# Will this change to a Trainium2 kernel pass its check?

The kernel runs 3 model parts in a row (pythia1b, helium, granmoe) on the 8 cores of one Trainium2 chip. It is written with Tile and Bass and kept as a source tree under src/, which a build step joins into one file. The check builds it, runs it in the instruction-level simulator with the race detector on, and compares the outputs with a reference. The source before the change passes.

## The change

~~~diff
--- a/src/common/consts.py
+++ b/src/common/consts.py
@@ -9,7 +9,6 @@
     ("ident", "const", 1856, (P, P), BF16, "front", "final"),
     ("ones", "const", 2112, (P, P), BF16, "front", "final"),
     ("causal", "const", 2368, (P, P), BF16, "front", "final"),
-    ("turn", "const", 2624, (64, 64), BF16, "front", "final"),
     ("eps", "const", 2752, (P, 1), F32, "front", "final"),
     ("eps_ln", "const", 2784, (P, 1), F32, "front", "final"),
 ]
@@ -25,7 +24,4 @@
     k.settle("pool", pool.memset(a["causal"], 0.0))
     causal = a["causal"]
     pool.affine_select(out=causal, in_=causal, pattern=[[-1, P]], base=0, channel_multiplier=1, compare_op=OPS.is_ge, fill=MASKED)
-    k.settle("pool", pool.memset(a["turn"], 0.0))
-    k.settle("pool", diagonal(k, a["turn"], 32, -1.0))
-    k.settle("pool", diagonal(k, a["turn"], -32, 1.0))
 
--- a/src/common/vectors.py
+++ b/src/common/vectors.py
@@ -74,6 +74,8 @@
         made = k.done("dve", k.dve.transpose(by_token, k.a["trig_raw"][:, which]))
         yield
     k.hold(k.dve, made)
-    k.tables_made = k.done("dve", k.dve.tensor_copy(k.a["rope_tab"][32:], k.a["rope_tab"][:32]))
+    for which, sign in enumerate((1.0, -1.0)):
+        copied = k.dve.tensor_scalar(k.a["rope_tab"][32:, which, :], k.a["rope_tab"][:32, which, :], sign, None, ALU.mult)
+    k.tables_made = k.done("dve", copied)
     yield
 
--- a/src/pythia1b/load.py
+++ b/src/pythia1b/load.py
@@ -6,8 +6,8 @@
     return [(f"x{n}_{part}", k.a["x"][:, n, cols], x[:, n, cols]) for n in range(3)]
 def projections(k):
     loads = []
-    for half in range(2):
-        for name in ("w_v", "w_q", "w_k"):
+    for name in ("w_v", "w_q", "w_k"):
+        for half in range(2):
             loads.append((f"{name}{half}", k.a[name][:, half, :], rows_by_block(k.ins["pythia1b_" + name], 2, LANES)[:, half, :]))
     return loads
 def up(k):
--- a/src/pythia1b/project.py
+++ b/src/pythia1b/project.py
@@ -2,7 +2,7 @@
 from src.common.shapes import OWN, P, T, TILES, by_tile
 from src.pythia1b.config import LANES, ROWS
 from src.pythia1b.plan import B_K, B_Q
-Q_BANK, K_BANK = 2, 4
+Q_BANK, K_BANK = 4, 6
 def values(k, d):
     w = by_tile(k.a["w_v"], LANES)
     if d == 0:
@@ -12,29 +12,35 @@
     pair, single = k.a.f32(0, P, 2, OWN), k.a.f32(1, P, OWN)
     for n in range(ROWS):
         out = pair[:, n, :] if n < 2 else single
-        k.v_last = k.pe.matmul(out, k.a["h_a"][:, d, n * P : (n + 1) * P], w[:, d, :], start=d == 0 and n != 1, stop=d == TILES - 1, skip_group_check=True)
-def channels(k, name, d, bank):
+        last = k.pe.matmul(out, k.a["h_a"][:, d, n * P : (n + 1) * P], w[:, d, :], start=d == 0 and n != 1, stop=d == TILES - 1, skip_group_check=True)
+    return last
+def channels(k, name, bank):
     w = by_tile(k.a[name], LANES)
-    k.hold(k.pe, k.loaded[f"{name}{d // 8}"])
     for e in range(2):
-        if d == 0:
-            k.bank(bank + e)
-        last = k.pe.matmul(k.a.f32(bank + e, P, T), w[:, d, e * P : (e + 1) * P], k.a["h_a"][:, d, :], start=d == 0, stop=d == TILES - 1)
-    return last
-def evacuate(k):
-    k.q_made, k.k_made = [None] * 2, [None] * 2
-    k.hold(k.act, k.q_filled, k.biases_made)
-    k.hold(k.dve, k.k_filled, k.biases_made)
-    for e in range(2):
-        bias = k.a["bias"][:, B_Q + e : B_Q + e + 1]
-        k.q_made[e] = k.done("act", k.act.activation(k.a["q_t"][:, e, :], k.a.f32(Q_BANK + e, P, T), ACT.Identity, bias=bias, scale=1.0))
-        k.release(Q_BANK + e, k.q_made[e])
-        bias = k.a["bias"][:, B_K + e : B_K + e + 1]
-        k.k_made[e] = k.done("dve", k.dve.tensor_scalar(k.a["k_t"][:, e, :], k.a.f32(K_BANK + e, P, T), bias, None, ALU.add))
-        k.release(K_BANK + e, k.k_made[e])
-    k.hold(k.act, k.v_filled)
+        k.bank(bank + e)
+    for d in range(TILES):
+        k.hold(k.pe, k.loaded[f"{name}{d // 8}"])
+        for e in range(2):
+            last = k.pe.matmul(k.a.f32(bank + e, P, T), w[:, d, e * P : (e + 1) * P], k.a["h_a"][:, d, :], start=d == 0, stop=d == TILES - 1)
+    return k.done("pe", last)
+def keep_values(k, filled):
+    k.hold(k.act, filled)
     k.act.copy(k.a["v_r"][:, 0:2, :], k.a.f32(0, P, 2, OWN))
     k.v_ready = k.done("act", k.act.copy(k.a["v_r"][:, 2, :], k.a.f32(1, P, OWN)))
     k.release(0, k.v_ready)
     k.release(1, k.v_ready)
+def keep_query(k, filled):
+    k.q_made = [None] * 2
+    k.hold(k.act, filled, k.biases_made)
+    for e in range(2):
+        bias, out = k.a["bias"][:, B_Q + e : B_Q + e + 1], k.a.f32(Q_BANK + e, P, T)
+        k.q_made[e] = k.done("act", k.act.activation(k.a["q_t"][:, e, :], out, ACT.Identity, bias=bias, scale=1.0))
+        k.release(Q_BANK + e, k.q_made[e])
+def keep_key(k, filled):
+    k.k_made = [None] * 2
+    k.hold(k.dve, filled, k.biases_made)
+    for e in range(2):
+        bias = k.a["bias"][:, B_K + e : B_K + e + 1]
+        k.k_made[e] = k.done("dve", k.dve.tensor_scalar(k.a["k_t"][:, e, :], k.a.f32(K_BANK + e, P, T), bias, None, ALU.add))
+        k.release(K_BANK + e, k.k_made[e])
 
--- a/src/pythia1b/prompt.py
+++ b/src/pythia1b/prompt.py
@@ -2,54 +2,50 @@
 from src.common.kit import take
 from src.common.warm import warm
 from src.pythia1b import attend, mlp, norm, project, rope, spread
-UP_BANKS = (6, 6, 7, 7, 0, 2, 3, 0)
+UP_BANKS = (2, 2, 3, 3, 0, 6, 7, 0)
 def front(k):
     k.h_a_ready, k.h_m_ready, k.hid_ready, k.turned = [None] * 16, [None] * 16, {}, []
     k.act.preload_act_table_set("natural_log_exp_and_others")
     norm.emit(k)
-    filled = [None] * 2
     warm(k, 58)
-    spread_row(k, 0, filled)
-    gains = vectors.turn_gains(k, 3)
+    spread_row(k, 0)
+    vectors.turn_gains(k, 1)
     warm(k, 6)
-    biases = vectors.turn_biases(k, 2)
-    vectors.keep_gains(k, 3, gains)
-    vectors.keep_biases(k, 2, biases)
-    warm(k, 14)
-    spread_row(k, 1, filled)
-    warm(k, 8)
-    spread_row(k, 2, filled)
-    warm(k, 9)
-    return filled
-def spread_row(k, n, filled):
-    for pair in range(2):
-        filled[pair] = spread.transpose(k, n, pair)
+    turned = vectors.turn_biases(k, 1)
+    vectors.keep_gains(k, 1, turned)
+    vectors.keep_biases(k, 1, turned)
+    warm(k, 16)
+    spread_row(k, 1)
+    warm(k, 4)
+    return spread_row(k, 2)
+def spread_row(k, n):
+    return [spread.transpose(k, n, pair) for pair in range(spread.EARLY)]
 def projections(k, filled):
     tables = vectors.turn_tables(k)
+    for pair in range(spread.EARLY):
+        spread.for_attention(k, pair, filled[pair], "act" if pair == 1 else "dve")
+    for pair in range(spread.EARLY):
+        spread.for_mlp(k, pair)
     for pair in range(8):
-        spread.evacuate(k, pair, filled[pair])
-        if pair > 1:
-            take(tables, 1)
+        if pair in (4, 5):
+            rows = [spread.transpose(k, n, pair + 2) for n in range(3)]
+            spread.for_attention(k, pair + 2, rows[-1], "dve")
+            spread.for_mlp(k, pair + 2)
         for d in (2 * pair, 2 * pair + 1):
-            project.values(k, d)
-            if d == 15:
-                k.v_filled = k.done("pe", k.v_last)
-            last = project.channels(k, "w_q", d, project.Q_BANK)
-            if d == 15:
-                k.q_filled = k.done("pe", last)
-            last = project.channels(k, "w_k", d, project.K_BANK)
-        if pair < 6:
-            filled.append([spread.transpose(k, n, pair + 2) for n in spread.ROW_ORDER][-1])
-    k.k_filled = k.done("pe", last)
-    project.evacuate(k)
+            last = project.values(k, d)
+    v_filled = k.done("pe", last)
+    take(tables)
+    q_filled = project.channels(k, "w_q", project.Q_BANK)
+    project.keep_values(k, v_filled)
+    project.keep_query(k, q_filled)
+    k.turned.append(rope.turn(k, "q_t", k.q_made[0]))
+    k.k_filled = project.channels(k, "w_k", project.K_BANK)
+    project.keep_key(k, k.k_filled)
 def attention_and_up(k):
     def up(f):
         filled[f] = mlp.up(k, f, 1, UP_BANKS[f])
-    filled, slow = {}, mlp.up_slowly(k, 1, (6, 7))
-    take(slow, 2)
-    swapped = [rope.swap(k, name, bank, made[0]) for name, bank, made in (("q_t", 2, k.q_made), ("k_t", 3, k.k_made))]
-    for name, bank, mark in (("q_t", 2, swapped[0]), ("k_t", 3, swapped[1])):
-        k.turned.append(rope.turn(k, name, bank, mark))
+    filled, slow = {}, mlp.up_slowly(k, 1, (2, 3))
+    k.turned.append(rope.turn(k, "k_t", k.k_made[0]))
     take(slow)
     filled |= dict.fromkeys(range(4), k.now("pe"))
     banks = (4, 5, 1)
@@ -63,9 +59,9 @@
     up(6)
     for f in range(7):
         mlp.gelu(k, f, 1, UP_BANKS[f], filled[f], f % 2 if f < 4 else 0)
-    copied = [attend.transpose(k, m, (1, 6, 7)[m], divided[-1]) for m in range(3)]
+    copied = [attend.transpose(k, m, (1, 2, 3)[m], divided[-1]) for m in range(3)]
     up(7)
     for e in range(2):
-        attend.mix(k, e, 2 + e, copied[-1])
+        attend.mix(k, e, 4 + e, copied[-1])
     mlp.gelu(k, 7, 1, UP_BANKS[7], filled[7])
 
--- a/src/pythia1b/rope.py
+++ b/src/pythia1b/rope.py
@@ -1,15 +1,10 @@
 from src.common.kit import ALU
-from src.common.shapes import T
-def swap(k, name, bank, ready):
-    k.bank(bank)
-    k.hold(k.pe, ready)
-    return k.done("pe", k.pe.matmul(k.a.f32(bank, 64, T), k.a["turn"], k.a[name][0:64, 0, :], start=True, stop=True))
-def turn(k, name, bank, swapped):
+def turn(k, name, made):
     tab, tmp, v = k.a["rope_tab"], k.a["rope_tmp"], k.a[name][0:64, 0, :]
-    k.hold(k.dve, swapped, k.tables_made, k.now("dve"))
+    k.hold(k.dve, made, k.tables_made, k.now("dve"))
     k.dve.tensor_tensor(tmp[:, 0, :], v, tab[:, 0, :], ALU.mult)
-    read = k.done("dve", k.dve.tensor_tensor(tmp[:, 1, :], k.a.f32(bank, 64, T), tab[:, 1, :], ALU.mult))
-    k.release(bank, read)
-    k.hold(k.dve, read)
+    for here, there in ((slice(32, 64), slice(0, 32)), (slice(0, 32), slice(32, 64))):
+        last = k.dve.tensor_tensor(tmp[there, 1, :], v[here], tab[here, 1, :], ALU.mult)
+    k.settle("dve", last)
     return k.done("dve", k.dve.tensor_tensor(v, tmp[:, 0, :], tmp[:, 1, :], ALU.add))
 
--- a/src/pythia1b/second.py
+++ b/src/pythia1b/second.py
@@ -8,7 +8,7 @@
 KEY_BANKS = (0, 2, 3, 4)
 EARLY_TOKENS, LATE_TOKENS = slice(0, EARLY), slice(EARLY, HALF)
 def up_first_half(k):
-    for f, bank in enumerate((4, 5, 1, 6, 7, 0, 2, 3)):
+    for f, bank in enumerate((6, 7, 4, 5, 1, 0, 2, 3)):
         mlp.gelu(k, f, 0, bank, mlp.up(k, f, 0, bank))
     k.up_done = k.now("pe")
     for _ in prepare.fold_weights(k):
--- a/src/pythia1b/spread.py
+++ b/src/pythia1b/spread.py
@@ -2,24 +2,30 @@
 from src.common.shapes import P, T
 from src.pythia1b.config import LANES
 from src.pythia1b.plan import BIAS_A, BIAS_M, GAIN_A, GAIN_M
-ROW_ORDER = (0, 1, 2)
+EARLY = 6
 def bank_of(pair):
-    return 6 + pair % 2
+    return 2 + pair % EARLY
 def transpose(k, n, pair):
     k.hold(k.pe, k.normed[n])
-    if n == ROW_ORDER[0]:
+    if n == 0:
         k.bank(bank_of(pair))
     out = k.a.bf16(bank_of(pair), P, 2, T)
     x = k.a["x"][:, n, :].rearrange("p (i q j) -> p i j q", i=2, j=LANES)
     for d in (2 * pair, 2 * pair + 1):
         last = k.pe.transpose(out[:, d % 2, n * P : (n + 1) * P], x[:, d // LANES, d % LANES, :], k.a["ident"])
     return k.done("pe", last)
-def evacuate(k, pair, filled):
+def for_attention(k, pair, filled, engine):
     out, g = k.a.bf16(bank_of(pair), P, 2, T), k.a["gains"]
-    k.hold(k.dve, filled, k.gains_made)
+    k.hold(k.dve if engine == "dve" else k.act, filled, k.gains_made)
     for d in (2 * pair, 2 * pair + 1):
-        gain, bias = g[:, GAIN_A + d : GAIN_A + d + 1], g[:, BIAS_A + d : BIAS_A + d + 1]
-        k.h_a_ready[d] = k.done("dve", k.dve.tensor_scalar(k.a["h_a"][:, d, :], out[:, d % 2, :], gain, bias, ALU.mult, ALU.add))
+        gain, bias, h = g[:, GAIN_A + d : GAIN_A + d + 1], g[:, BIAS_A + d : BIAS_A + d + 1], k.a["h_a"][:, d, :]
+        if engine == "dve":
+            inst = k.dve.tensor_scalar(h, out[:, d % 2, :], gain, bias, ALU.mult, ALU.add)
+        else:
+            inst = k.act.activation(h, out[:, d % 2, :], ACT.Identity, bias=bias, scale=gain)
+        k.h_a_ready[d] = k.done(engine, inst)
+def for_mlp(k, pair):
+    out, g = k.a.bf16(bank_of(pair), P, 2, T), k.a["gains"]
     k.hold(k.act, k.h_a_ready[2 * pair + 1])
     for d in (2 * pair, 2 * pair + 1):
         gain, bias = g[:, GAIN_M + d : GAIN_M + d + 1], g[:, BIAS_M + d : BIAS_M + d + 1]
~~~

## Review

The change moves PSUM banks, drops the tile turn, changes rope and splits the evacuation. This look asks which banks turn_gains, turn_biases and turn_tables take in src/common/vectors.py, and when they release them.

~~~text
$ cat -n src/common/vectors.py | sed -n '1,78p'
1	from concourse import bass
2	from src.common.kit import ALU
3	from src.common.shapes import OWN, P, T
4	from src.pythia1b.plan import B_DOWN, B_K, B_O, B_OUT, B_Q, B_UP, B_V
5	GAINS = {"rows_8": (("g_a", 0), ("b_a", 2), ("g_m", 4), ("b_m", 6), ("b_up", 8))}
6	BIASES = {"rows_1": (("b_q", 0), ("b_k", 2)), "rows_2": (("b_v", 0), ("b_o", 1), ("b_down", 2))}
7	TOKENS = T // 32
8	LATER = {"rows_2": (("helium_g_m", 3), ("granmoe_g_a", 11))}
9	def _rows(k, groups):
10	    for to, rows in groups.items():
11	        tile = k.a[to]
12	        for name, first in rows:
13	            v = k.ins[name if "helium" in name or "granmoe" in name else "pythia1b_" + name].rearrange("(r c) -> r c", c=tile.shape[1])
14	            yield tile[first : first + v.shape[0], :], v
15	def load_gains(k):
16	    for group, rows in (("gains", GAINS), ("biases", BIASES)):
17	        for out, in_ in _rows(k, rows):
18	            k.small[group].mark(k.act.dma_start(out=out, in_=in_))
19	def load_small(k):
20	    for out, in_ in _rows(k, LATER):
21	        k.small["biases"].mark(k.sp.dma_start(out=out, in_=in_))
22	    for n, name in enumerate(("cos", "sin")):
23	        k.small["biases"].mark(k.sp.dma_start(out=k.a["row_trig"][:, n, :], in_=k.ins["granmoe_" + name][:, :]))
24	    for n, name in enumerate(("cos", "sin")):
25	        v = k.ins["pythia1b_" + name].rearrange("(p j) e -> p j e", j=TOKENS)
26	        k.small["trig"].mark(k.sp.dma_start(out=k.a["trig_raw"][:, n], in_=v))
27	def load_own(k):
28	    rank = k.sp.partition_id()
29	    k.is_root = rank < 1
30	    own = k.ins["pythia1b_x"][:, bass.ds(rank * OWN, OWN)].rearrange("(n p) d -> p n d", p=P)
31	    k.small["rest"].mark(k.sp.dma_start(out=k.a["x_own"], in_=own))
32	def _transposed(k, name, lanes, out):
33	    rows = k.a[name].shape[0]
34	    source = k.a[name].rearrange("r (q j) -> r j q", j=lanes)
35	    for j in range(lanes):
36	        last = k.pe.transpose(out[:, j, :rows], source[:, j, :], k.a["ident"][:rows, :rows])
37	    return last
38	def _turned(k, bank):
39	    flat = k.a.bf16(bank, P, 128)
40	    return flat[:, :80].rearrange("p (j r) -> p j r", j=8), flat[:, 80:112].rearrange("p (j r) -> p j r", j=2), flat[:, 112:116]
41	def turn_gains(k, bank):
42	    k.bank(bank)
43	    k.hold(k.pe, k.small["gains"].now())
44	    return k.done("pe", _transposed(k, "rows_8", 8, _turned(k, bank)[0]))
45	def keep_gains(k, bank, turned):
46	    ln = _turned(k, bank)[0]
47	    k.hold(k.act, turned)
48	    k.gains_made = k.done("act", k.act.copy(k.a["gains"][:, :64].rearrange("p (r j) -> p j r", j=8), ln[:, :, :8]))
49	    k.release(bank, k.done("act", k.act.copy(k.a["bias"][:, B_UP : B_UP + 8], ln[:, :, 8])))
50	def turn_biases(k, bank):
51	    k.bank(bank)
52	    k.hold(k.pe, k.small["biases"].now())
53	    _, pairs, single = _turned(k, bank)
54	    _transposed(k, "rows_2", 2, pairs)
55	    k.pe.transpose(single, k.a["rows_1"], k.a["ident"][:4, :4])
56	    return k.done("pe", k.pe.matmul(_trig_row(k, bank), k.a["ones"][:1, :], k.a["row_trig"], start=True, stop=True))
57	def _trig_row(k, bank):
58	    return k.a.f32(bank, P, 128)[:, 64:].rearrange("p (w e) -> p w e", w=2)
59	def keep_biases(k, bank, turned):
60	    _, pairs, single = _turned(k, bank)
61	    bias = k.a["bias"]
62	    k.hold(k.act, turned)
63	    k.act.copy(k.a["g_trig"], _trig_row(k, bank))
64	    k.act.copy(bias[:, B_Q : B_K + 2], single)
65	    k.act.copy(bias[:, B_V : B_DOWN + 2].rearrange("p (r j) -> p j r", j=2), pairs[:, :, :3])
66	    k.biases_made = k.done("act", k.act.copy(k.a["gains"][:, 64:].rearrange("p (r j) -> p j r", j=2), pairs[:, :, 3:15]))
67	    k.release(bank, k.biases_made)
68	    k.hold(k.pool, k.biases_made)
69	    k.done("pool", k.pool.tensor_tensor(bias[:, B_OUT:], bias[:, B_O:B_DOWN], bias[:, B_DOWN : B_DOWN + 2], ALU.add))
70	def turn_tables(k):
71	    k.hold(k.dve, k.small["trig"].now())
72	    for which in range(2):
73	        by_token = k.a["rope_tab"][:32, which, :].rearrange("e (p j) -> e j p", j=TOKENS)
74	        made = k.done("dve", k.dve.transpose(by_token, k.a["trig_raw"][:, which]))
75	        yield
76	    k.hold(k.dve, made)
77	    k.tables_made = k.done("dve", k.dve.tensor_copy(k.a["rope_tab"][32:], k.a["rope_tab"][:32]))
78	    yield
~~~

This look asks what the tail of the old evacuate in src/pythia1b/spread.py does, since the changed for_mlp keeps that tail.

~~~text
$ cat -n src/pythia1b/spread.py | sed -n '1,27p'
1	from src.common.kit import ACT, ALU
2	from src.common.shapes import P, T
3	from src.pythia1b.config import LANES
4	from src.pythia1b.plan import BIAS_A, BIAS_M, GAIN_A, GAIN_M
5	ROW_ORDER = (0, 1, 2)
6	def bank_of(pair):
7	    return 6 + pair % 2
8	def transpose(k, n, pair):
9	    k.hold(k.pe, k.normed[n])
10	    if n == ROW_ORDER[0]:
11	        k.bank(bank_of(pair))
12	    out = k.a.bf16(bank_of(pair), P, 2, T)
13	    x = k.a["x"][:, n, :].rearrange("p (i q j) -> p i j q", i=2, j=LANES)
14	    for d in (2 * pair, 2 * pair + 1):
15	        last = k.pe.transpose(out[:, d % 2, n * P : (n + 1) * P], x[:, d // LANES, d % LANES, :], k.a["ident"])
16	    return k.done("pe", last)
17	def evacuate(k, pair, filled):
18	    out, g = k.a.bf16(bank_of(pair), P, 2, T), k.a["gains"]
19	    k.hold(k.dve, filled, k.gains_made)
20	    for d in (2 * pair, 2 * pair + 1):
21	        gain, bias = g[:, GAIN_A + d : GAIN_A + d + 1], g[:, BIAS_A + d : BIAS_A + d + 1]
22	        k.h_a_ready[d] = k.done("dve", k.dve.tensor_scalar(k.a["h_a"][:, d, :], out[:, d % 2, :], gain, bias, ALU.mult, ALU.add))
23	    k.hold(k.act, k.h_a_ready[2 * pair + 1])
24	    for d in (2 * pair, 2 * pair + 1):
25	        gain, bias = g[:, GAIN_M + d : GAIN_M + d + 1], g[:, BIAS_M + d : BIAS_M + d + 1]
26	        k.h_m_ready[d] = k.done("act", k.act.activation(k.a["h_m"][:, d, :], out[:, d % 2, :], ACT.Identity, bias=bias, scale=gain))
27	    k.release(bank_of(pair), k.h_m_ready[2 * pair + 1])
~~~

This look asks where src/pythia1b/plan.py places x, h_a, h_m, rope_tab, rope_tmp, q_t and the weights and from which stage to which stage each lives.

~~~text
$ cat -n src/pythia1b/plan.py | sed -n '1,57p'
1	from src.common.arena import BF16, F32
2	from src.common.shapes import EARLY, HALF, LATE, OWN, P, T, TILES
3	BUFFERS = [
4	    ("x", "w1", 0, (P, 3, 2048), BF16, "front", "front"),
5	    ("w_v", "w1", 12288, (P, 2, 2048), BF16, "front", "qk"),
6	    ("w_q", "w1", 20480, (P, 2, 2048), BF16, "front", "qk"),
7	    ("w_k", "w1", 28672, (P, 2, 2048), BF16, "front", "qk"),
8	    ("h_a", "w1", 36864, (P, TILES, T), BF16, "front", "qk"),
9	    ("h_m", "w1", 49280, (P, TILES, T), BF16, "front", "up"),
10	    ("w_up", "w2", 0, (P, 2, 8192), BF16, "front", "up"),
11	    ("w_o", "w3", 0, (P, 2, 2048), BF16, "front", "decode"),
12	    ("w_down", "w3", 8192, (P, 8, 2048), BF16, "front", "decode"),
13	    ("hid_b", "act", 0, (P, 8, HALF), BF16, "attend", "down_b"),
14	    ("hid_a", "act", 3072, (P, 8, HALF), BF16, "up", "decode"),
15	    ("q_t", "act", 6144, (P, 2, T), BF16, "qk", "attend"),
16	    ("k_t", "act", 7680, (P, 2, T), BF16, "qk", "attend"),
17	    ("trig_raw", "act", 9216, (32, 2, T // 32, 32), BF16, "front", "qk"),
18	    ("junk", "act", 12288, (P, 2048), BF16, "front", "front"),
19	    ("v_r", "act", 13824, (P, 3, OWN), BF16, "qk", "attend"),
20	    ("probs", "act", 11520, (P, 3, T), BF16, "attend", "attend"),
21	    ("probs_t", "act", 9216, (P, 3, T), BF16, "attend", "attend"),
22	    ("mix_t", "act", 15360, (P, 2, T), BF16, "attend", "decode"),
23	    ("rope_tab", "act", 16896, (64, 2, T), BF16, "front", "attend"),
24	    ("rope_tmp", "act", 18432, (64, 2, T), F32, "attend", "attend"),
25	    ("x_own", "act", 66176, (P, 3, OWN), BF16, "front", "decode"),
26	    ("send_b", "act", 21504, (P, TILES, HALF), BF16, "down_b", "down_a"),
27	    ("recv_b0", "act", 27648, (P, 8, HALF), BF16, "front", "down_a"),
28	    ("recv_b1", "act", 30720, (P, 8, HALF), BF16, "front", "down_a"),
29	    ("recv_y0", "act", 6144, (P, 8, HALF), BF16, "down_b", "gate_up"),
30	    ("recv_y1", "act", 9216, (P, 8, HALF), BF16, "down_b", "gate_up"),
31	    ("send_early", "w1", 56832, (P, TILES, EARLY), BF16, "down_b", "hdown"),
32	    ("recv_early", "act", 16896, (P, 8, 2 * EARLY), BF16, "down_b", "hdown"),
33	    ("send_late", "w1", 26624, (P, TILES, LATE), BF16, "hdown", "decode"),
34	    ("recv_late", "w1", 42496, (P, 8, 2 * LATE), BF16, "hdown", "decode"),
35	    ("own_b", "const", 4096, (P, 2, HALF), BF16, "down_b", "decode"),
36	    ("own_early", "const", 4864, (P, 2, EARLY), BF16, "hdown", "decode"),
37	    ("fold_tmp", "act", 12288, (P, 2, 2 * EARLY), F32, "down_b", "decode"),
38	    ("piece_b", "act", 67712, (96, 2, OWN), BF16, "down_a", "hdown"),
39	    ("piece_early", "w1", 37376, (P, OWN), BF16, "hdown", "decode"),
40	    ("rows_b", "act", 36864, (96, 2, 2048), BF16, "down_a", "gate_up"),
41	    ("rows_early", "w1", 28672, (P, 2048), BF16, "hdown", "final"),
42	    ("rows_late", "w1", 32768, (LATE, 2048), BF16, "hdown", "final"),
43	    ("gains", "const", 0, (P, 88), F32, "front", "final"),
44	    ("rows_8", "const", 4096, (9, 1024), BF16, "front", "front"),
45	    ("rows_1", "const", 352, (4, P), BF16, "front", "front"),
46	    ("rows_2", "act", 68736, (15, OWN), BF16, "front", "decode"),
47	    ("pick_biases", "act", 69248, (3, P), BF16, "front", "decode"),
48	    ("bias", "const", 928, (P, 20), F32, "front", "final"),
49	    ("stats", "const", 1024, (P, 3, 24), F32, "front", "front"),
50	    ("moments", "const", 1312, (P, 3, 2), F32, "front", "front"),
51	    ("norm_scale", "const", 1344, (P, 3), F32, "front", "front"),
52	    ("act_sums", "const", 1376, (P, 4), F32, "front", "front"),
53	    ("row_max", "const", 1408, (P, 3, 2), F32, "front", "down_a"),
54	    ("row_sum", "const", 1440, (P, 3, 2), F32, "front", "down_a"),
55	]
56	GAIN_A, BIAS_A, GAIN_M, BIAS_M, GAIN_H, GAIN_G = 0, 16, 32, 48, 64, 80
57	B_Q, B_K, B_V, B_O, B_DOWN, B_UP, B_OUT = 0, 2, 4, 6, 8, 10, 18
~~~

The plan lists rope_tmp from attend and x only in front. This look asks what settle, done, bank, release and now do in src/common/kit.py.

~~~text
$ cat -n src/common/kit.py | sed -n '1,39p'
1	from itertools import islice
2	from concourse import mybir
3	from src.common.order import ENGINES, Bank, Count, Section, hold
4	from src.common.stream import Stream
5	ALU = mybir.AluOpType
6	ACT = mybir.ActivationFunctionType
7	class Kit:
8	    def __init__(self, tc, arena, ins, outs):
9	        self.tc, self.nc, self.a, self.ins, self.outs = tc, tc.nc, arena, ins, outs
10	        self.pe, self.act, self.dve = tc.nc.tensor, tc.nc.scalar, tc.nc.vector
11	        self.pool, self.sp = tc.nc.gpsimd, tc.nc.sync
12	        self.counts = {name: Count(self, "count_" + name) for name in ENGINES}
13	        self.banks = [Bank(b) for b in range(8)]
14	        self.section, self.seen = None, {}
15	        self.stream = Stream(self)
16	        self.small = {name: Count(self, "small_" + name, step=16) for name in ("gains", "trig", "biases", "rest")}
17	        self.loaded, self.ports, self.squared = {}, {}, ()
18	    def all_counts(self):
19	        return [*self.counts.values(), *self.stream.slots, *self.small.values()]
20	    def open(self, name, ends=("pe", "act", "dve")):
21	        return Section(self, name, ends)
22	    def hold(self, engine, *marks):
23	        hold(self, engine, marks)
24	    def done(self, engine, inst):
25	        return self.counts[engine].mark(inst)
26	    def settle(self, engine, inst):
27	        mark = self.done(engine, inst)
28	        self.hold(getattr(self, engine), mark)
29	        return mark
30	    def now(self, engine):
31	        return self.counts[engine].now()
32	    def bank(self, number):
33	        self.hold(self.pe, *self.banks[number].free)
34	        self.banks[number].free = ()
35	    def release(self, number, *marks):
36	        self.banks[number].free += marks
37	def take(steps, n=99):
38	    for _ in islice(steps, n):
39	        pass
~~~

prompt.py lists banks 4, 5 and 1 for the attention, and with the change banks 4 and 5 belong to the query projection. This look asks which marks and banks src/pythia1b/attend.py waits for.

~~~text
$ cat -n src/pythia1b/attend.py | sed -n '1,50p'
1	from concourse import mybir
2	from src.common.kit import ACT, ALU
3	from src.common.shapes import P, T
4	from src.pythia1b.config import ROWS, SCORE_SCALE
5	from src.pythia1b.plan import B_V
6	def scores(k, n, bank):
7	    keys = P * (n + 1)
8	    k.bank(bank)
9	    k.hold(k.pe, *k.turned, k.q_made[1], k.k_made[1])
10	    out = k.a.f32(bank, P, T)[:, :keys]
11	    for e in range(2):
12	        k.pe.matmul(out, k.a["q_t"][:, e, n * P : keys], k.a["k_t"][:, e, :keys], start=e == 0, stop=False)
13	    return k.done("pe", k.pe.matmul(out[:, n * P : keys], k.a["ident"], k.a["causal"], start=False, stop=True))
14	def softmax(k, n, bank, scored):
15	    keys = P * (n + 1)
16	    s = k.a.f32(bank, P, T)[:, :keys]
17	    top, total, p = k.a["row_max"][:, n, :], k.a["row_sum"][:, n, :], k.a["probs"][:, n, :keys]
18	    k.hold(k.dve, scored)
19	    k.settle("dve", k.dve.tensor_reduce(top[:, 0:1], s, axis=mybir.AxisListType.X, op=ALU.max))
20	    k.hold(k.act, k.done("dve", k.dve.tensor_scalar(top[:, 1:2], top[:, 0:1], -SCORE_SCALE, None, ALU.mult)))
21	    powers = k.done("act", k.act.activation(p, s, ACT.Exp, bias=top[:, 1:2], scale=SCORE_SCALE, accum_out=total[:, 0:1]))
22	    k.release(bank, powers)
23	    return powers
24	def divide(k, n, powers):
25	    keys = P * (n + 1)
26	    total, p = k.a["row_sum"][:, n, :], k.a["probs"][:, n, :keys]
27	    k.hold(k.dve, powers)
28	    k.settle("dve", k.dve.reciprocal(total[:, 1:2], total[:, 0:1]))
29	    return k.done("dve", k.dve.tensor_scalar(p, p, total[:, 1:2], None, ALU.mult))
30	def transpose(k, m, bank, divided):
31	    k.bank(bank)
32	    k.hold(k.pe, divided)
33	    out = k.a.bf16(bank, P, T)
34	    for n in range(m, ROWS):
35	        last = k.pe.transpose(out[:, n * P : (n + 1) * P], k.a["probs"][:, n, m * P : (m + 1) * P], k.a["ident"])
36	    k.hold(k.dve, k.done("pe", last))
37	    copied = k.done("dve", k.dve.tensor_copy(k.a["probs_t"][:, m, m * P :], out[:, m * P :]))
38	    k.release(bank, copied)
39	    return copied
40	def mix(k, e, bank, copied):
41	    k.bank(bank)
42	    k.hold(k.pe, k.v_ready, copied)
43	    out = k.a.f32(bank, P, T)
44	    for m in range(ROWS):
45	        v = k.a["v_r"][:, m, :].rearrange("p (q j) -> p j q", j=2)[:, e, :]
46	        last = k.pe.matmul(out[:, m * P :], v, k.a["probs_t"][:, m, m * P :], start=m == 0, stop=m == ROWS - 1)
47	    k.hold(k.act, k.done("pe", last))
48	    mixed = k.done("act", k.act.activation(k.a["mix_t"][:, e, :], out, ACT.Identity, bias=k.a["bias"][:, B_V + e : B_V + e + 1], scale=1.0))
49	    k.release(bank, mixed)
50	    k.mixed = mixed
~~~

The change drops the tile turn and uses rope_tmp earlier, in projections, while its plan row still starts at attend. This look asks who in src names turn, rope_tab, rope_tmp, tables_made, h_a_ready, h_m_ready, q_filled, k_filled, v_filled, v_ready or turned.

~~~text
$ grep -rnE '"turn"|rope_tab|rope_tmp|tables_made|h_[am]_ready|[qkv]_filled|v_ready|k\.turned|v_last|ROW_ORDER|gains_made|biases_made' src
src/schedule.py:84:    k.stream.feed(h_load.gate(k) + h_load.up_low(k), k.k_filled)
src/common/consts.py:12:    ("turn", "const", 2624, (64, 64), BF16, "front", "final"),
src/common/consts.py:28:    k.settle("pool", pool.memset(a["turn"], 0.0))
src/common/consts.py:29:    k.settle("pool", diagonal(k, a["turn"], 32, -1.0))
src/common/consts.py:30:    k.settle("pool", diagonal(k, a["turn"], -32, 1.0))
src/common/vectors.py:48:    k.gains_made = k.done("act", k.act.copy(k.a["gains"][:, :64].rearrange("p (r j) -> p j r", j=8), ln[:, :, :8]))
src/common/vectors.py:66:    k.biases_made = k.done("act", k.act.copy(k.a["gains"][:, 64:].rearrange("p (r j) -> p j r", j=2), pairs[:, :, 3:15]))
src/common/vectors.py:67:    k.release(bank, k.biases_made)
src/common/vectors.py:68:    k.hold(k.pool, k.biases_made)
src/common/vectors.py:73:        by_token = k.a["rope_tab"][:32, which, :].rearrange("e (p j) -> e j p", j=TOKENS)
src/common/vectors.py:77:    k.tables_made = k.done("dve", k.dve.tensor_copy(k.a["rope_tab"][32:], k.a["rope_tab"][:32]))
src/pythia1b/spread.py:5:ROW_ORDER = (0, 1, 2)
src/pythia1b/spread.py:10:    if n == ROW_ORDER[0]:
src/pythia1b/spread.py:19:    k.hold(k.dve, filled, k.gains_made)
src/pythia1b/spread.py:22:        k.h_a_ready[d] = k.done("dve", k.dve.tensor_scalar(k.a["h_a"][:, d, :], out[:, d % 2, :], gain, bias, ALU.mult, ALU.add))
src/pythia1b/spread.py:23:    k.hold(k.act, k.h_a_ready[2 * pair + 1])
src/pythia1b/spread.py:26:        k.h_m_ready[d] = k.done("act", k.act.activation(k.a["h_m"][:, d, :], out[:, d % 2, :], ACT.Identity, bias=bias, scale=gain))
src/pythia1b/spread.py:27:    k.release(bank_of(pair), k.h_m_ready[2 * pair + 1])
src/pythia1b/mlp.py:9:    k.hold(k.pe, k.loaded[f"w_up{d // 4}"], k.h_m_ready[d])
src/pythia1b/project.py:11:    k.hold(k.pe, k.h_a_ready[d], k.loaded[f"w_v{d // 8}"])
src/pythia1b/project.py:15:        k.v_last = k.pe.matmul(out, k.a["h_a"][:, d, n * P : (n + 1) * P], w[:, d, :], start=d == 0 and n != 1, stop=d == TILES - 1, skip_group_check=True)
src/pythia1b/project.py:26:    k.hold(k.act, k.q_filled, k.biases_made)
src/pythia1b/project.py:27:    k.hold(k.dve, k.k_filled, k.biases_made)
src/pythia1b/project.py:35:    k.hold(k.act, k.v_filled)
src/pythia1b/project.py:37:    k.v_ready = k.done("act", k.act.copy(k.a["v_r"][:, 2, :], k.a.f32(1, P, OWN)))
src/pythia1b/project.py:38:    k.release(0, k.v_ready)
src/pythia1b/project.py:39:    k.release(1, k.v_ready)
src/pythia1b/rope.py:6:    return k.done("pe", k.pe.matmul(k.a.f32(bank, 64, T), k.a["turn"], k.a[name][0:64, 0, :], start=True, stop=True))
src/pythia1b/rope.py:8:    tab, tmp, v = k.a["rope_tab"], k.a["rope_tmp"], k.a[name][0:64, 0, :]
src/pythia1b/rope.py:9:    k.hold(k.dve, swapped, k.tables_made, k.now("dve"))
src/pythia1b/plan.py:23:    ("rope_tab", "act", 16896, (64, 2, T), BF16, "front", "attend"),
src/pythia1b/plan.py:24:    ("rope_tmp", "act", 18432, (64, 2, T), F32, "attend", "attend"),
src/pythia1b/prompt.py:7:    k.h_a_ready, k.h_m_ready, k.hid_ready, k.turned = [None] * 16, [None] * 16, {}, []
src/pythia1b/prompt.py:36:                k.v_filled = k.done("pe", k.v_last)
src/pythia1b/prompt.py:39:                k.q_filled = k.done("pe", last)
src/pythia1b/prompt.py:42:            filled.append([spread.transpose(k, n, pair + 2) for n in spread.ROW_ORDER][-1])
src/pythia1b/prompt.py:43:    k.k_filled = k.done("pe", last)
src/pythia1b/prompt.py:52:        k.turned.append(rope.turn(k, name, bank, mark))
src/pythia1b/attend.py:9:    k.hold(k.pe, *k.turned, k.q_made[1], k.k_made[1])
src/pythia1b/attend.py:42:    k.hold(k.pe, k.v_ready, copied)
(41 lines in all)
~~~

The grep showed that turn is used in rope.py and consts.py, and that k_filled gates a feed at schedule.py line 84. Open hazards: bytes under rope_tmp, trig_raw read after k_filled, partition rules. This look asks which plan rows in src occupy the act zone, to find tiles sharing bytes 18432 to 21504 with rope_tmp or bytes 9216 to 10752 with trig_raw.

~~~text
$ grep -rnE '^ +\("[a-z_0-9]+", "act",' src
src/pythia1b/plan.py:13:    ("hid_b", "act", 0, (P, 8, HALF), BF16, "attend", "down_b"),
src/pythia1b/plan.py:14:    ("hid_a", "act", 3072, (P, 8, HALF), BF16, "up", "decode"),
src/pythia1b/plan.py:15:    ("q_t", "act", 6144, (P, 2, T), BF16, "qk", "attend"),
src/pythia1b/plan.py:16:    ("k_t", "act", 7680, (P, 2, T), BF16, "qk", "attend"),
src/pythia1b/plan.py:17:    ("trig_raw", "act", 9216, (32, 2, T // 32, 32), BF16, "front", "qk"),
src/pythia1b/plan.py:18:    ("junk", "act", 12288, (P, 2048), BF16, "front", "front"),
src/pythia1b/plan.py:19:    ("v_r", "act", 13824, (P, 3, OWN), BF16, "qk", "attend"),
src/pythia1b/plan.py:20:    ("probs", "act", 11520, (P, 3, T), BF16, "attend", "attend"),
src/pythia1b/plan.py:21:    ("probs_t", "act", 9216, (P, 3, T), BF16, "attend", "attend"),
src/pythia1b/plan.py:22:    ("mix_t", "act", 15360, (P, 2, T), BF16, "attend", "decode"),
src/pythia1b/plan.py:23:    ("rope_tab", "act", 16896, (64, 2, T), BF16, "front", "attend"),
src/pythia1b/plan.py:24:    ("rope_tmp", "act", 18432, (64, 2, T), F32, "attend", "attend"),
src/pythia1b/plan.py:25:    ("x_own", "act", 66176, (P, 3, OWN), BF16, "front", "decode"),
src/pythia1b/plan.py:26:    ("send_b", "act", 21504, (P, TILES, HALF), BF16, "down_b", "down_a"),
src/pythia1b/plan.py:27:    ("recv_b0", "act", 27648, (P, 8, HALF), BF16, "front", "down_a"),
src/pythia1b/plan.py:28:    ("recv_b1", "act", 30720, (P, 8, HALF), BF16, "front", "down_a"),
src/pythia1b/plan.py:29:    ("recv_y0", "act", 6144, (P, 8, HALF), BF16, "down_b", "gate_up"),
src/pythia1b/plan.py:30:    ("recv_y1", "act", 9216, (P, 8, HALF), BF16, "down_b", "gate_up"),
src/pythia1b/plan.py:32:    ("recv_early", "act", 16896, (P, 8, 2 * EARLY), BF16, "down_b", "hdown"),
src/pythia1b/plan.py:37:    ("fold_tmp", "act", 12288, (P, 2, 2 * EARLY), F32, "down_b", "decode"),
src/pythia1b/plan.py:38:    ("piece_b", "act", 67712, (96, 2, OWN), BF16, "down_a", "hdown"),
src/pythia1b/plan.py:40:    ("rows_b", "act", 36864, (96, 2, 2048), BF16, "down_a", "gate_up"),
src/pythia1b/plan.py:46:    ("rows_2", "act", 68736, (15, OWN), BF16, "front", "decode"),
src/pythia1b/plan.py:47:    ("pick_biases", "act", 69248, (3, P), BF16, "front", "decode"),
src/granmoe/plan.py:6:    ("k_past", "act", 36864, (ROWS, SEQS, LANES * HEAD), BF16, "front", "down_b"),
src/granmoe/plan.py:7:    ("v_stage", "act", 36864, (ROWS, SEQS, LANES * HEAD), BF16, "hdown", "decode"),
src/granmoe/plan.py:9:    ("g_wq", "act", 49152, (P, TILES, 2 * HEAD), BF16, "front", "up"),
src/granmoe/plan.py:10:    ("g_wk", "act", 51200, (P, TILES, HEAD), BF16, "front", "up"),
src/granmoe/plan.py:11:    ("g_wv", "act", 52224, (P, TILES, HEAD), BF16, "front", "up"),
src/granmoe/plan.py:12:    ("f_tmp", "act", 53248, (P, 2, TILES * HEAD), F32, "front", "up"),
src/granmoe/plan.py:14:    ("keys_t", "act", 49152, (P, PAIRS, COLUMNS), BF16, "down_b", "decode"),
src/granmoe/plan.py:15:    ("f_q", "act", 57984, (P, TILES, 2, 2 * HEAD), BF16, "front", "decode"),
src/granmoe/plan.py:16:    ("f_k", "act", 62080, (P, TILES, 2 * HEAD), BF16, "front", "decode"),
src/granmoe/plan.py:17:    ("f_v", "act", 64128, (P, TILES, 2 * HEAD), BF16, "front", "decode"),
src/helium/plan.py:9:    ("h_sq", "act", 21504, (P, 2, 8, HALF), BF16, "gate_up", "gate_up"),
src/helium/plan.py:10:    ("h_in0", "act", 27648, (P, 8, HALF), BF16, "gate_up", "gate_up"),
src/helium/plan.py:11:    ("h_in1", "act", 30720, (P, 8, HALF), BF16, "gate_up", "gate_up"),
src/helium/plan.py:12:    ("h_hid", "act", 0, (P, 7, HALF), BF16, "gate_up", "hdown"),
src/helium/plan.py:13:    ("h_root", "act", 14336, (P, HALF), F32, "gate_up", "gate_up"),
src/helium/plan.py:14:    ("h_tmp0", "act", 33792, (P, 2, HALF), F32, "gate_up", "gate_up"),
(46 lines in all)
~~~

Of the 40 rows shown only recv_early at 16896, from down_b, starts inside the ranges of rope_tab and rope_tmp; six rows were cut off. This look asks where src/helium/plan.py places its tiles, those of the feed after k_filled included.

~~~text
$ cat -n src/helium/plan.py | sed -n '1,25p'
1	from src.common.arena import BF16, F32
2	from src.common.shapes import HALF, P, TILES
3	from src.helium.config import HIDDEN
4	BUFFERS = [
5	    ("w_gate", "w1", 0, (P, 8, 2 * HIDDEN), BF16, "attend", "gate_up"),
6	    ("h_up_lo", "w1", 28160, (P, 6, 2 * HIDDEN), BF16, "attend", "gate_up"),
7	    ("h_up_hi", "w1", 49280, (P, 2, 2 * HIDDEN), BF16, "down_b", "gate_up"),
8	    ("h_down", "w2", 0, (P, 7, 2048), BF16, "down_b", "hdown"),
9	    ("h_sq", "act", 21504, (P, 2, 8, HALF), BF16, "gate_up", "gate_up"),
10	    ("h_in0", "act", 27648, (P, 8, HALF), BF16, "gate_up", "gate_up"),
11	    ("h_in1", "act", 30720, (P, 8, HALF), BF16, "gate_up", "gate_up"),
12	    ("h_hid", "act", 0, (P, 7, HALF), BF16, "gate_up", "hdown"),
13	    ("h_root", "act", 14336, (P, HALF), F32, "gate_up", "gate_up"),
14	    ("h_tmp0", "act", 33792, (P, 2, HALF), F32, "gate_up", "gate_up"),
15	    ("h_tmp1", "act", 35328, (P, 2, HALF), F32, "gate_up", "gate_up"),
16	    ("send_h", "act", 21504, (P, TILES, HALF), BF16, "hdown", "decode"),
17	    ("send_x", "const", 5632, (P, 192), BF16, "hdown", "decode"),
18	    ("recv_h0", "act", 27648, (P, 8, HALF), BF16, "hdown", "decode"),
19	    ("recv_h1", "act", 30720, (P, 8, HALF), BF16, "hdown", "decode"),
20	    ("recv_x", "act", 6144, (P, 8, 192), BF16, "hdown", "decode"),
21	    ("y_last", "const", 6016, (P, 2, 4, 24), BF16, "gate_up", "decode"),
22	    ("own_h", "act", 14336, (P, 2, HALF), BF16, "decode", "decode"),
23	    ("rows_h0", "w1", 0, (96, 2048), BF16, "hdown", "final"),
24	    ("rows_h1", "w1", 4096, (96, 2048), BF16, "hdown", "final"),
25	]
~~~

The plan of helium puts w_gate at w1 0 and h_up_lo at w1 28160, both clear of trig_raw, so late table reads cannot be hit by that feed. This look asks what the docs say of start partitions for tensor_tensor and tensor_scalar operands.

~~~text
$ grep -rnE '(start|base)[ _]?partition|same partition|partitions? (must|should)|cross.?partition' docs
(library or docs, not printed)
~~~

The grep pointed to docs/trainium-docs/engines/02-vector-engine.md line 357, which is about where the inputs of tensor_tensor in SBUF begin. This look asks what else that page says around that line.

~~~text
$ cat -n docs/trainium-docs/engines/02-vector-engine.md | sed -n '350,364p'
(library or docs, not printed)
~~~

Page 02-vector-engine.md lines 350 to 357 add a hang condition reported by the race detector for a kind A of instruction. This look asks how lines 310 to 350 define A, to judge the changed rope tensor_tensor.

~~~text
$ cat -n docs/trainium-docs/engines/02-vector-engine.md | sed -n '305,351p'
(library or docs, not printed)
~~~

Page 02-vector-engine.md line 347 takes as kind A an instruction whose two SBUF tensor inputs begin in unequal quadrants; the inputs of each changed rope tensor_tensor start together at 32 or 0, so that hazard is closed. This look asks what sign and offset diagonal gave turn in src/common/consts.py, to compare with the signed sine table.

~~~text
$ cat -n src/common/consts.py | sed -n '1,30p'
1	from concourse import mybir
2	from src.common.arena import BF16, F32
3	from src.common.shapes import P
4	EPS = 1e-6
5	EPS_LN = 1e-5
6	MASKED = -(2.0**100)
7	OPS = mybir.AluOpType
8	BUFFERS = [
9	    ("ident", "const", 1856, (P, P), BF16, "front", "final"),
10	    ("ones", "const", 2112, (P, P), BF16, "front", "final"),
11	    ("causal", "const", 2368, (P, P), BF16, "front", "final"),
12	    ("turn", "const", 2624, (64, 64), BF16, "front", "final"),
13	    ("eps", "const", 2752, (P, 1), F32, "front", "final"),
14	    ("eps_ln", "const", 2784, (P, 1), F32, "front", "final"),
15	]
16	def diagonal(k, ap, shift, value, step=1):
17	    return k.pool.affine_select(out=ap, in_=ap, pattern=[[-step, ap.shape[-1]]], base=-shift, channel_multiplier=1, compare_op=OPS.not_equal, fill=value)
18	def emit(k):
19	    pool, a = k.pool, k.a
20	    k.settle("pool", pool.memset(a["ident"], 0.0))
21	    diagonal(k, a["ident"], 0, 1.0)
22	    pool.memset(a["eps_ln"], EPS_LN)
23	    pool.memset(a["eps"], EPS)
24	    pool.memset(a["ones"], 1.0)
25	    k.settle("pool", pool.memset(a["causal"], 0.0))
26	    causal = a["causal"]
27	    pool.affine_select(out=causal, in_=causal, pattern=[[-1, P]], base=0, channel_multiplier=1, compare_op=OPS.is_ge, fill=MASKED)
28	    k.settle("pool", pool.memset(a["turn"], 0.0))
29	    k.settle("pool", diagonal(k, a["turn"], 32, -1.0))
30	    k.settle("pool", diagonal(k, a["turn"], -32, 1.0))
~~~

consts.py lines 16, 17, 29 and 30 give turn a minus one at p = j + 32 and plus one at p = j - 32, matching the signed table. The hazards of banks, bytes and signs came out closed on the lines read. Does the check on the changed kernel agree?

## Verdict

1. The change keeps six transposed pairs in banks 2 to 7, projects queries in 4 and 5 and keys in 6 and 7, and replaces the turn matmul by a signed sine table.
2. Banks: gains and biases share bank 1 in disjoint columns (vectors.py lines 40 and 58), and keep_gains and keep_biases both wait for the mark of turn_biases. The later writers read here call k.bank (spread.transpose for n = 0 alone), which waits for the release marks; scores, transpose and mix reuse 4, 5, 1, 2 and 3 after them.
3. rope_tmp (18432 to 21504) is used earlier; rows starting in that range or running into it belong to down_b or later. The late trig_raw read is clear of the feed after k_filled, since w_gate and h_up_lo lie in w1.
4. Sign: turn had minus one at p = j + 32 and plus one at p = j - 32; the new table gives the same products. Input quadrants are equal, so no DVE hang; settle precedes the add.
5. The heaviest risk, the cross-partition output, is likely accepted: the old tensor_copy already shifted 0 to 32.

Forecast: passes.

## The check

~~~text
tile_stack_pythia1b_helium_granmoe.py: 42 modules, 1711 lines
Relative error of output 0 in the simulator: 4.123e-03
Relative error of output 1 in the simulator: 4.885e-03
Relative error of output 2 in the simulator: 4.939e-03
1 passed
~~~

## What the pass rests on

The check passed, with relative errors of 4.123e-03, 4.885e-03 and 4.939e-03. Pairs 6 and 7 reuse banks 2 and 3, where act reads pairs 0 and 1 in for_mlp. Does the k.bank wait in spread.transpose alone order that reuse, so that the race detector objects without it?

With six early pairs, bank_of puts pair 6 in bank 2 and pair 7 in bank 3, where for_mlp still lets act read pairs 0 and 1. The k.bank call in spread.transpose makes pe wait for the release mark h_m_ready. The pe waits on h_a_ready before it cover for_attention, and for_mlp comes later on act. Without the call, the transposes of pair 6 should write bank 2 with nothing ordering them after act's reads, a data race.

~~~diff
--- a/src/pythia1b/spread.py
+++ b/src/pythia1b/spread.py
@@ -7,8 +7,6 @@
     return 2 + pair % EARLY
 def transpose(k, n, pair):
     k.hold(k.pe, k.normed[n])
-    if n == 0:
-        k.bank(bank_of(pair))
     out = k.a.bf16(bank_of(pair), P, 2, T)
     x = k.a["x"][:, n, :].rearrange("p (i q j) -> p i j q", i=2, j=LANES)
     for d in (2 * pair, 2 * pair + 1):
~~~

A data race: the race detector should raise RaceCondition between a pe transpose writing bank 2 (or bank 3) and an act activation of for_mlp reading that bank, likely on several workers.

~~~text
tile_stack_pythia1b_helium_granmoe.py: 42 modules, 1709 lines
E   concourse.bass_interp.WorkerRaceCondition: Worker process crashed during simulation: 1 (exit code 1), 2 (exit code 1), 3 (exit code 1), 4 (exit code 1), 5 (exit code 1), 6 (exit code 1), 7 (exit code 1), 8 (exit code 1)
E   Worker 1 raised bass_rust.PsumBankConflict: PSUM bank conflict (core 0): PE WRITE(bank2) and the earlier Activation READ(bank2) both use PSUM bank 2, partitions 0-31, and nothing orders them: the earlier instruction is Activation instruction #32 and engine PE is only synchronized with Activation instructions through #30. Two engines may not access one 2048-byte PSUM bank within the same 32-partition quadrant at the same time, reads included and whether or not their bytes overlap (here partitions 0-127 on Activation and 0-127 on PE): the bank is one single-ported RAM per partition and the hardware does not arbitrate. On trn2 the NEFF runs to completion and NRT reports TRAINIUM_NC_ERROR_TYPE_PSUM_COLLISION (NRT_EXEC_COMPLETED_WITH_ERR, code 1004), a colliding read can return corrupted data and a colliding Activation or DVE write is mostly dropped; measured for every pairing of a PE write, an Activation read or write and a DVE read or write in one block, clean across quadrants and across banks. Order the two with a semaphore wait, or put them on different banks. (neuron-cc's schedul
E   Prior Instruction I-442 : ACT Activation out=[dt.bfloat16@timed_kernel/h_m_440_set+384:[[6144, 128], [1, 384]]] in=[dt.bfloat16@bank2_set+384:[[1024, 128], [1, 384]], dt.float32@timed_kernel/gains_361_set+49:[[88, 128], [1, 1]], dt.float32@timed_kernel/gains_361_set+33:[[88, 128], [1, 1]], 0] func=ActivationFunctionType.Identity  update:S[count_act]++1 layer=timed_kernel
E   Current Instruction I-493 :  PE Matmult out=[dt.bfloat16@bank2_set:[[1024, 128], [1, 128]]] in=[dt.bfloat16@timed_kernel/ident_97_set:[[128, 128], [1, 128]], dt.bfloat16@timed_kernel/x_140_set+1028:[[6144, 128], [8, 128]]] start_tensor_calc=True stop_tensor_calc=True is_transpose=True tile_size=(128, 128) tile_position=(0, 0)  layer=timed_kernel
E   Prior READ AP: PhysicalAccessPattern(ap=[[1024, 128], [1, 384]], offset=384, dtype=dt.bfloat16, dynamic_ap_info=None, memref='bank2', memsetref='bank2_set', shape_register=None, bass_ap=None)
E   Current WRITE AP: PhysicalAccessPattern(ap=[[1024, 128], [1, 128]], offset=0, dtype=dt.bfloat16, dynamic_ap_info=None, memref='bank2', memsetref='bank2_set', shape_register=None, bass_ap=None)
E   Prior Instruction Traceback:
E     File "test_sim_stack_pythia1b_helium_granmoe.py", line 1161, in test_tile_stack_pythia1b_helium_granmoe
E       _rtest()
E     File "test_sim_stack_pythia1b_helium_granmoe.py", line 867, in test_tile_stack_pythia1b_helium_granmoe
E       _ret = tile_stack_pythia1b_helium_granmoe_kernel(tc, ins, outs)
E     File "src/main.py:23, in tile_stack_pythia1b_helium_granmoe_kernel
E       schedule__run(k)
E     File "src/schedule.py:19, in schedule__run
E       schedule__layer_one(k)
E     File "src/schedule.py:83, in schedule__layer_one
E       pythia1b_prompt__projections(k, pythia1b_prompt__front(k))
E     File "src/pythia1b/prompt.py:28, in pythia1b_prompt__projections
E       pythia1b_spread__for_mlp(k, pair)
E     File "src/pythia1b/spread.py:30, in pythia1b_spread__for_mlp
E       k.h_m_ready[d] = k.done("act", k.act.activation(k.a["h_m"][:, d, :], out[:, d % 2, :], common_kit__ACT.Identity, bias=bias, scale=gain))
E   Current Instruction Traceback:
E     File "test_sim_stack_pythia1b_helium_granmoe.py", line 1161, in test_tile_stack_pythia1b_helium_granmoe
E       _rtest()
E     File "test_sim_stack_pythia1b_helium_granmoe.py", line 867, in test_tile_stack_pythia1b_helium_granmoe
E       _ret = tile_stack_pythia1b_helium_granmoe_kernel(tc, ins, outs)
E     File "src/main.py:23, in tile_stack_pythia1b_helium_granmoe_kernel
E       schedule__run(k)
E     File "src/schedule.py:19, in schedule__run
E       schedule__layer_one(k)
E     File "src/schedule.py:83, in schedule__layer_one
E       pythia1b_prompt__projections(k, pythia1b_prompt__front(k))
E     File "src/pythia1b/prompt.py:31, in pythia1b_prompt__projections
E       rows = [pythia1b_spread__transpose(k, n, pair + 2) for n in range(3)]
E     File "src/pythia1b/spread.py:13, in pythia1b_spread__transpose
E       last = k.pe.transpose(out[:, d % 2, n * common_shapes__P : (n + 1) * common_shapes__P], x[:, d // pythia1b_config__LANES, d % pythia1b_config__LANES, :], k.a["ident"])
E   (The other workers' errors are in this exception's `raised`, and on stderr.)
1 failed
~~~

## Why

In src/pythia1b/spread.py, pair 6 returns to bank 2, which pair 0 used. for_mlp releases that bank with the count_act mark h_m_ready, and k.bank in transpose makes PE wait for it. With that call removed the run failed: PE was synchronized with Activation only through #30, while the for_mlp read of bank 2 was #32. The runs do not isolate the other parts, such as the signed sine table or the sharing of bank 1.

The try foresaw the place and the engines but not the kind: worker 1 raised PsumBankConflict, and the printed read and write share bank 2 but no bytes.

In both versions that passed, a later pair's first transpose into a reused bank waited for the earlier pair's h_m_ready; with that wait removed from the changed kernel, the check failed.

Read before the verdict: src/common/vectors.py:1-78, src/pythia1b/spread.py:1-27, src/pythia1b/plan.py:1-57, src/common/kit.py:1-39, src/pythia1b/attend.py:1-50, src/helium/plan.py:1-25, docs/trainium-docs/engines/02-vector-engine.md:350-364, docs/trainium-docs/engines/02-vector-engine.md:305-351, src/common/consts.py:1-30.
